# Will this change to a Trainium2 kernel pass its check?

The kernel runs 3 model parts in a row (electra, cnx2, lstm) on the 8 cores of one Trainium2 chip. It is written with Tile and Bass and kept as a source tree under src/, which a build step joins into one file. The check builds it, runs it in the instruction-level simulator with the race detector on, and compares the outputs with a reference. The source before the change passes.

## The change

~~~diff
--- a/src/lstm/config.py
+++ b/src/lstm/config.py
@@ -18,8 +18,8 @@
     "lstm_w_mdown": (None, SPLIT),
     "lstm_b_mdown": (SPLIT,),
 }
-CHUNKS = ((0, 4), (4, 4), (8, 3), (11, 1))
-BANKS = {"prepare": (5, 6), "gates": (0, 1), "proj": (2, 3), "flip": (4,), "up": (5,), "down": (6,)}
+CHUNKS = ((0, 4), (4, 4), (8, 2), (10, 2))
+BANKS = {"prepare": (5, 6), "gates": (0, 1), "proj": (2, 3), "flip": (4,), "up": (5,), "down": (6, 6, 0, 1)}
 def slot(kt):
     j, t = divmod(kt, 3)
     return (2 * j + t, 0) if t < 2 else (2 * j, 1)
--- a/src/lstm/tail.py
+++ b/src/lstm/tail.py
@@ -50,13 +50,9 @@
     yield
     for m in range(HT):
         up(env, i, m)
-        if n > 32:
-            env.exchange.gather(t("hall")[:, :, m, :], t("hid")[:, m, :], "R p n -> S p R n")
-            yield
-    if n == 32:
-        env.exchange.gather(t("hall")[:], t("hid")[:], "R p m n -> S p R m n")
+        env.exchange.gather(t("hall")[:, :, m, :], t("hid")[:, m, :], "R p n -> S p R n")
         yield
-    ys = env.arena.turn(BANKS["down"], [n, OWN], name="ldown")
+    ys = env.arena.bank(BANKS["down"][i], [n, OWN], name="ldown")
     bias_row(env, ys[:], n, env.tile("l_bdown")[:])
     for m in range(HT):
         for r in range(8):
--- a/src/schedule.py
+++ b/src/schedule.py
@@ -46,7 +46,7 @@
     y1 = env.dram["y1"] = env.nc.dram_tensor("y1_rows", [384, 768], BF16)
     y2 = env.dram["y2"] = env.nc.dram_tensor("y2_rows", [384, 1536], BF16)
     names = ["l_xin", "l_trail", "l_rows", *(f"l_{t}_{i}" for i in range(len(CHUNKS)) for t in ("all_stats", "hin", "hall"))]
-    env.exchange.open(3 + STEPS + 1 + sum(4 if steps == 1 else 6 for _, steps in CHUNKS), [env.tile(n)[:] for n in names] + [env.dram["y0"][:, :], y1[:, :], y2[:, :]], stream="lstm")
+    env.exchange.open(3 + STEPS + 1 + 6 * len(CHUNKS), [env.tile(n)[:] for n in names] + [env.dram["y0"][:, :], y1[:, :], y2[:, :]], stream="lstm")
 def next_round(env):
     env.exchange.close()
     open_second_round(env)
~~~

## Review

The diff alters CHUNKS, BANKS, the tail's gathers and its PSUM bank choice for ldown. Starting from the tail hunk, this read asks how the tail function uses the banks, which tiles it fills, and what follows the ldown accumulation.

~~~text
$ cat -n src/lstm/tail.py | sed -n '1,80p'
1	from src.common.env import ACT, ALU
2	from src.common.norms import inverse_root
3	from src.common.pipeline import accumulate
4	from src.common.transposes import flip
5	from src.common.vectors import column
6	from src.lstm.config import BANKS, CHUNKS, EPS, HT, KT, OWN, SEQ, slot
7	from src.lstm.plan import HID
8	def tiles(env, i):
9	    return lambda name: env.tile(f"l_{name}_{i}")
10	def bias_row(env, ps, n, bias):
11	    env.nc.tensor.matmul(ps, lhsT=env.tile("ones")[0:1, :n], rhs=bias, start=True, stop=False)
12	class Projection:
13	    def __init__(self, env):
14	        self.env, self.ps = env, None
15	    def step(self, i):
16	        env, nc = self.env, self.env.nc
17	        first, steps = next(c for c in CHUNKS if c[0] <= i < sum(c))
18	        if i == first:
19	            self.ps = env.arena.turn(BANKS["proj"], [steps * SEQ, OWN], name="proj")
20	        out = self.ps[(i - first) * SEQ : (i - first + 1) * SEQ, :]
21	        bias_row(env, out, SEQ, env.tile("l_bo")[:])
22	        for kt in range(KT):
23	            q, b = slot(kt)
24	            nc.tensor.matmul(out, lhsT=env.tile("l_trail")[:, i + 1, q, b, :], rhs=env.tile("l_wo")[:, kt, :], start=False, stop=kt == KT - 1)
25	def up(env, i, m):
26	    nc, t, n, w, cols = env.nc, tiles(env, i), CHUNKS[i][1] * SEQ, env.tile("l_up"), env.tile("l_hid_cols")
27	    ps = env.arena.turn(BANKS["up"], [128, n], name="lup")
28	    pairs = [(w[:, kt, m * 128 : (m + 1) * 128], t("hin")[:, kt, :]) for kt in range(KT)]
29	    relu = lambda: nc.scalar.activation(t("hid")[:, m, :], ps[:], ACT.Relu, bias=column(env, "l_hid", HID, "lstm_b_mup")[:, m : m + 1])
30	    with env.pipes["side"].section(f"up_{i}_{m}") as s:
31	        full = s.fill(ps, accumulate(ps[:], pairs), [w, t("hin")])
32	        s.run("scalar", relu, [t("hid"), cols], [full], empties=[ps])
33	def tail(env, i, ps):
34	    nc, t, (first, steps) = env.nc, tiles(env, i), CHUNKS[i]
35	    n, rows = steps * SEQ, slice(first * SEQ, (first + steps) * SEQ)
36	    nc.vector.tensor_tensor(t("z")[:], ps[:], t("res")[:], ALU.add)
37	    nc.vector.bn_stats(t("stats")[:], t("z")[:])
38	    env.exchange.gather(t("all_stats")[:], t("stats")[:], "R p c -> S p R c")
39	    yield
40	    small, zn, znT, out = t("small"), t("zn"), t("znT"), t("hin")
41	    nc.vector.bn_aggr(small[:, 0:2], t("all_stats")[:].rearrange("p r c -> p (r c)"))
42	    inverse_root(env, small[:, 2:3], small[:, 1:2], EPS)
43	    nc.vector.tensor_scalar(zn[:], t("z")[:], small[:, 0:1], small[:, 2:3], op0=ALU.subtract, op1=ALU.mult)
44	    nc.vector.tensor_tensor(zn[:], zn[:], env.tile("l_g")[:n, :], ALU.mult)
45	    nc.vector.tensor_tensor(t("znb")[:], zn[:], env.tile("l_b")[:n, :], ALU.add)
46	    flip(env, znT[:, 0:1, :], [t("znb")[:, 0:128]], BANKS["flip"], nc.vector.tensor_copy)
47	    flip(env, znT[0:64, 1:2, :], [t("znb")[:, 128:192]], BANKS["flip"], nc.vector.tensor_copy)
48	    pairs = [(out[:, 0:8, :], znT[:, 0, :]), (out[:, 8:12, :], znT[0:64, 1, :])]
49	    env.exchange.send(pairs, out[:], repeat="R (b u) n -> S (R u) b n", sizes={"u": 16})
50	    yield
51	    for m in range(HT):
52	        up(env, i, m)
53	        if n > 32:
54	            env.exchange.gather(t("hall")[:, :, m, :], t("hid")[:, m, :], "R p n -> S p R n")
55	            yield
56	    if n == 32:
57	        env.exchange.gather(t("hall")[:], t("hid")[:], "R p m n -> S p R m n")
58	        yield
59	    ys = env.arena.turn(BANKS["down"], [n, OWN], name="ldown")
60	    bias_row(env, ys[:], n, env.tile("l_bdown")[:])
61	    for m in range(HT):
62	        for r in range(8):
63	            nc.tensor.matmul(ys[:], lhsT=t("hall")[:, r, m, :], rhs=env.tile("l_down")[:, HT * r + m, :], start=False, stop=(m, r) == (HT - 1, 7))
64	        if m < HT - 1:
65	            yield
66	    nc.vector.tensor_tensor(t("y")[:], ys[:], t("z")[:], ALU.add)
67	    if i == len(CHUNKS) - 1:
68	        env.exchange.gather(env.tile("l_rows")[:], t("y")[:], "R p c -> S p R c")
69	        nc.sync.dma_start(out=env.outs[2][rows, :].rearrange("p (r c) -> p r c", r=8), in_=env.tile("l_rows")[:])
70	        return
71	    every = env.dram["y2"]
72	    env.exchange.gather(every[rows, :].rearrange("p (r c) -> p r c", r=8), t("y")[:], "R p c -> S p R c")
73	    yield
74	    nc.sync.dma_start(out=env.outs[2][rows, :], in_=every[rows, :])
~~~

The diff takes ldown by env.arena.bank(BANKS["down"][i]) instead of the turn at line 59, and the tail lines show the accumulation yielding between m values at line 65. This asks where bank, turn, CHUNKS, BANKS and slots of these banks are defined and used in src.

~~~text
$ grep -rnE 'arena\.(bank|turn)|def (bank|turn)|CHUNKS|BANKS|tail\(|flip\(|weave|bank\(' src
src/electra/chain.py:4:from src.common.weave import run_all
src/electra/project.py:11:        flip(env, xT[:, :, t * 128 : (t + 1) * 128], [x[:, t, k * 128 : (k + 1) * 128] for k in range(K)], PROJECT["flip"], copy)
src/electra/project.py:15:    ps = env.arena.turn(PROJECT["qk"], [128, part.cols], name="qk")
src/electra/project.py:22:    ps = env.arena.bank(PROJECT["v"], [128, KEYS, 64], name="v")
src/electra/rows.py:14:    flip(env, t("mixT")[:], [got[:, k * 128 : (k + 1) * 128] for k in range(K)], part.banks["flip"], nc.vector.tensor_copy)
src/electra/rows.py:15:    ps = env.arena.bank(part.banks["out"], [128, K, n], name="out")
src/electra/rows.py:31:    ps = env.arena.turn(part.banks["up"], [128, GROUP, n], name="up")
src/electra/rows.py:45:    ps, last = env.arena.bank(part.banks["down"], [128, K, n], name="down"), (KH - 1, K - 1)
src/electra/attend.py:7:        ps = env.arena.turn(part.banks["scores"], [128, 2, 512], name="scores")
src/electra/attend.py:14:    row = env.arena.bank(part.banks["row"], [1, part.tiles, 128], name="maxrow")
src/electra/attend.py:22:        ps = env.arena.turn(part.banks["keys"], [128, part.cols], name="keys")
src/electra/attend.py:31:        ps = env.arena.turn(part.banks["mix"], [n, 4, 65], name="mix")
src/electra/load.py:32:    flip(env, b_up[:].unsqueeze(1), [env.tile("e_bup_rows")[:]], PROJECT["vectors"], env.nc.vector.tensor_copy)
src/electra/emit.py:11:    flip(env, y[:].rearrange("p (k c) -> p k c", c=128), [yT[:, k, :] for k in range(K)], (5, 6), nc.scalar.copy)
src/cnx2/config.py:16:BANKS = {"prepare": (5, 6), "piece": (0, 1, 2), "sums": (3, 4), "up": (0, 1, 2), "total": 3, "down": (0, 1, 2, 3, 4)}
src/cnx2/mlp.py:1:from src.cnx2.config import BANKS, CT, HALO, HIDDEN, HT, OWN, PADDED, PIECES, POS, WIN
src/cnx2/mlp.py:15:    ps = [env.arena.turn(BANKS["up"], [128, 8, OWN], name="up") for _ in range(HT)]
src/cnx2/mlp.py:37:    ps = env.arena.bank(BANKS["total"], [128, 8 * HT], name="total")
src/cnx2/mlp.py:52:        banks = [env.arena.turn(BANKS["down"], [128, n], name="down") for _ in piece]
src/cnx2/conv.py:1:from src.cnx2.config import BANKS, EPS, OWN, PIECES, TAPS
src/cnx2/conv.py:5:    return ColumnNorm(env, f"c_n_{b}", BANKS["sums"], chan(env, f"g_a{b}"), EPS)
src/cnx2/conv.py:9:    u = env.arena.turn(BANKS["piece"], [128, len(piece), OWN], name="conv")
src/cnx2/fold.py:1:from src.cnx2.config import BANKS, CT, HALO, OWN, PIECES
src/cnx2/fold.py:8:    ps = env.arena.turn(BANKS["piece"], [128, len(piece), got.shape[3]], name="fold")
src/cnx2/load.py:1:from src.cnx2.config import BANKS, CHANNEL, CT, HALO, HID, POS, TAPS
src/cnx2/load.py:24:    vectors.turn(env, "c_chan", BANKS["prepare"])
src/cnx2/load.py:26:    vectors.turn(env, "c_hid", BANKS["prepare"])
src/cnx2/load.py:36:    vectors.add_through(env, hid(env, f"b_up{b}"), env.tile(f"c_up_{b}"), chan(env, f"b_a{b}", "bf"), BANKS["prepare"])
src/cnx2/emit.py:4:from src.lstm.config import CHUNKS, OWN as UNITS, SEQ
src/cnx2/emit.py:14:    flip(env, rows[:].rearrange("p (k c) -> p k c", c=128), [y[:, k, :] for k in range(CT)], (5, 6), nc.scalar.copy)
src/cnx2/emit.py:19:    for i, (first, steps) in enumerate(CHUNKS):
src/schedule.py:13:from src.common.weave import Side
src/schedule.py:22:from src.lstm.config import CHUNKS, SHARDS as L_SHARDS, STEPS
src/schedule.py:48:    names = ["l_xin", "l_trail", "l_rows", *(f"l_{t}_{i}" for i in range(len(CHUNKS)) for t in ("all_stats", "hin", "hall"))]
src/schedule.py:49:    env.exchange.open(3 + STEPS + 1 + sum(4 if steps == 1 else 6 for _, steps in CHUNKS), [env.tile(n)[:] for n in names] + [env.dram["y0"][:, :], y1[:, :], y2[:, :]], stream="lstm")
src/common/arena.py:5:BANKS = 8
src/common/arena.py:40:    def bank(self, at, shape, dtype=F32, name="bank"):
src/common/arena.py:41:        assert at * BANK_BYTES + width(shape, dtype) <= BANKS * BANK_BYTES
src/common/arena.py:45:            self.lasting[key] = self.bank(at, shape, dtype, name=key)
src/common/arena.py:50:    def turn(self, banks, shape, dtype=F32, name="turn"):
(74 lines in all)
~~~

The grep placed bank and turn in src/common/arena.py at lines 40 and 50, and showed other users of banks 5, 6, 0 and 1 by number. This asks how a bank tile waits for the previous tile in that bank.

~~~text
$ cat -n src/common/arena.py | sed -n '1,62p'
1	import concourse.bass as bass
2	from src.common.env import BF16, F32
3	SBUF_BYTES = 207 * 1024
4	BANK_BYTES = 2048
5	BANKS = 8
6	SIZE = {BF16: 2, F32: 4}
7	def width(shape, dtype):
8	    n = SIZE[dtype]
9	    for d in shape[1:]:
10	        n *= d
11	    return -(-n // 32) * 32
12	def lay_out(plan, order):
13	    at = {stage: i for i, stage in enumerate(order)}
14	    placed, offsets = [], {}
15	    for name, (shape, dtype, first, last) in sorted(plan.items(), key=lambda kv: (-width(*kv[1][:2]), kv[0])):
16	        a, b, w = at[first], at[last], width(shape, dtype)
17	        assert a <= b, name
18	        busy = sorted((lo, hi) for lo, hi, c, d in placed if not (d < a or b < c))
19	        spot = 0
20	        for lo, hi in busy:
21	            if spot + w <= lo:
22	                break
23	            spot = max(spot, hi)
24	        offsets[name] = spot
25	        placed.append((spot, spot + w, a, b))
26	        assert spot + w <= SBUF_BYTES, f"{name}: SBUF is full at {spot + w}"
27	    return offsets, max(hi for _, hi, _, _ in placed)
28	class Arena:
29	    def __init__(self, tc, stack, plan, order):
30	        self.plan, self.tiles, self.lasting = plan, {}, {}
31	        self.offsets, self.used = lay_out(plan, order)
32	        self.sbuf = stack.enter_context(tc.tile_pool(name="arena", bufs=1))
33	        self.psum = stack.enter_context(tc.tile_pool(name="banks", bufs=1, space=bass.MemoryType.PSUM))
34	        self.turns = {}
35	    def tile(self, name):
36	        if name not in self.tiles:
37	            shape, dtype, _, _ = self.plan[name]
38	            self.tiles[name] = self.sbuf.tile(list(shape), dtype, name=name, tag=name, offset=self.offsets[name])
39	        return self.tiles[name]
40	    def bank(self, at, shape, dtype=F32, name="bank"):
41	        assert at * BANK_BYTES + width(shape, dtype) <= BANKS * BANK_BYTES
42	        return self.psum.tile(list(shape), dtype, name=f"{name}_{at}", tag=f"{name}_{at}_{self.count()}", offset=at * BANK_BYTES)
43	    def fixed(self, key, at, shape, dtype=F32):
44	        if key not in self.lasting:
45	            self.lasting[key] = self.bank(at, shape, dtype, name=key)
46	        return self.lasting[key]
47	    def count(self):
48	        self.turns["n"] = self.turns.get("n", 0) + 1
49	        return self.turns["n"]
50	    def turn(self, banks, shape, dtype=F32, name="turn"):
51	        k = self.turns[banks] = self.turns.get(banks, -1) + 1
52	        return self.bank(banks[k % len(banks)], shape, dtype, name)
~~~

The first grep was cut at 40 lines, so the lstm users of CHUNKS and BANKS were not all shown. This asks which lines of src/lstm use BANKS, CHUNKS, tail, pipes or the exchange.

~~~text
$ grep -rnE 'BANKS|CHUNKS|tail\(|arena\.|exchange\.|pipes|Side|side' src/lstm
src/lstm/recur.py:2:from src.lstm.config import BANKS, GATES, GROUPS, KT, SEQ, WIDE, XK, slot
src/lstm/recur.py:8:    env.exchange.gather(out, env.tile("l_hT")[:, i % 2, :], "R (q u) c -> S (R u) q c", sizes={"u": 16})
src/lstm/recur.py:13:    ps = env.arena.turn(BANKS["gates"], [128, GATES, WIDE], name="gates")
src/lstm/chain.py:6:from src.lstm.config import CHUNKS, STEPS
src/lstm/chain.py:8:    side, projection = env.side, tail.Projection(env)
src/lstm/chain.py:10:    side.finish("electra b")
src/lstm/chain.py:12:    side.finish("lstm prepare")
src/lstm/chain.py:13:    side.add("cnx2 emit", emit.emit(env))
src/lstm/chain.py:14:    side.add("electra emit b", e_emit.emit(env, SECOND))
src/lstm/chain.py:15:    side.add("unpack", emit.unpack(env))
src/lstm/chain.py:17:    side.go("unpack")
src/lstm/chain.py:18:    names = [f"tail {c}" for c in range(len(CHUNKS))]
src/lstm/chain.py:22:        side.go("unpack", 1)
src/lstm/chain.py:27:            for c, (first, steps) in enumerate(CHUNKS):
src/lstm/chain.py:29:                    side.add(names[c], tail.tail(env, c, projection.ps))
src/lstm/chain.py:31:            side.go("cnx2 emit" if i < 2 else "electra emit b")
src/lstm/chain.py:32:        warm(env, 1 if any(n in side.stages for n in names) else 6)
src/lstm/chain.py:33:        side.share(names, 2)
src/lstm/chain.py:36:    side.add(names[-1], tail.tail(env, len(CHUNKS) - 1, projection.ps))
src/lstm/chain.py:37:    side.race()
src/lstm/config.py:21:CHUNKS = ((0, 4), (4, 4), (8, 3), (11, 1))
src/lstm/config.py:22:BANKS = {"prepare": (5, 6), "gates": (0, 1), "proj": (2, 3), "flip": (4,), "up": (5,), "down": (6,)}
src/lstm/tail.py:6:from src.lstm.config import BANKS, CHUNKS, EPS, HT, KT, OWN, SEQ, slot
src/lstm/tail.py:17:        first, steps = next(c for c in CHUNKS if c[0] <= i < sum(c))
src/lstm/tail.py:19:            self.ps = env.arena.turn(BANKS["proj"], [steps * SEQ, OWN], name="proj")
src/lstm/tail.py:26:    nc, t, n, w, cols = env.nc, tiles(env, i), CHUNKS[i][1] * SEQ, env.tile("l_up"), env.tile("l_hid_cols")
src/lstm/tail.py:27:    ps = env.arena.turn(BANKS["up"], [128, n], name="lup")
src/lstm/tail.py:30:    with env.pipes["side"].section(f"up_{i}_{m}") as s:
src/lstm/tail.py:33:def tail(env, i, ps):
src/lstm/tail.py:34:    nc, t, (first, steps) = env.nc, tiles(env, i), CHUNKS[i]
src/lstm/tail.py:38:    env.exchange.gather(t("all_stats")[:], t("stats")[:], "R p c -> S p R c")
src/lstm/tail.py:46:    flip(env, znT[:, 0:1, :], [t("znb")[:, 0:128]], BANKS["flip"], nc.vector.tensor_copy)
src/lstm/tail.py:47:    flip(env, znT[0:64, 1:2, :], [t("znb")[:, 128:192]], BANKS["flip"], nc.vector.tensor_copy)
src/lstm/tail.py:49:    env.exchange.send(pairs, out[:], repeat="R (b u) n -> S (R u) b n", sizes={"u": 16})
src/lstm/tail.py:54:            env.exchange.gather(t("hall")[:, :, m, :], t("hid")[:, m, :], "R p n -> S p R n")
src/lstm/tail.py:57:        env.exchange.gather(t("hall")[:], t("hid")[:], "R p m n -> S p R m n")
src/lstm/tail.py:59:    ys = env.arena.turn(BANKS["down"], [n, OWN], name="ldown")
src/lstm/tail.py:67:    if i == len(CHUNKS) - 1:
src/lstm/tail.py:68:        env.exchange.gather(env.tile("l_rows")[:], t("y")[:], "R p c -> S p R c")
src/lstm/tail.py:72:    env.exchange.gather(every[rows, :].rearrange("p (r c) -> p r c", r=8), t("y")[:], "R p c -> S p R c")
(45 lines in all)
~~~

The arena lines show that a PSUM tile gets a new tag at a fixed offset, so reuse of a bank is left to Tile's release rules, and the lstm grep showed chain.py driving tails on a side queue beside gates in banks 0 and 1. This asks when tail 2 and tail 3 start and run against the recurrence.

~~~text
$ cat -n src/lstm/chain.py | sed -n '1,45p'
1	from src.cnx2 import emit
2	from src.common.warm import warm
3	from src.electra import emit as e_emit
4	from src.electra.config import SECOND
5	from src.lstm import recur, tail
6	from src.lstm.config import CHUNKS, STEPS
7	def run(env):
8	    side, projection = env.side, tail.Projection(env)
9	    emit.hand_over(env)
10	    side.finish("electra b")
11	    env.stream.advance("l_xin")
12	    side.finish("lstm prepare")
13	    side.add("cnx2 emit", emit.emit(env))
14	    side.add("electra emit b", e_emit.emit(env, SECOND))
15	    side.add("unpack", emit.unpack(env))
16	    warm(env, 6)
17	    side.go("unpack")
18	    names = [f"tail {c}" for c in range(len(CHUNKS))]
19	    ps = recur.drive(env, 0)
20	    for i in range(STEPS):
21	        recur.step(env, i, ps)
22	        side.go("unpack", 1)
23	        if i + 1 < STEPS:
24	            ps = recur.drive(env, i + 1)
25	        if i > 0:
26	            projection.step(i - 1)
27	            for c, (first, steps) in enumerate(CHUNKS):
28	                if first + steps == i:
29	                    side.add(names[c], tail.tail(env, c, projection.ps))
30	        if i in (0, 1, 2, 3):
31	            side.go("cnx2 emit" if i < 2 else "electra emit b")
32	        warm(env, 1 if any(n in side.stages for n in names) else 6)
33	        side.share(names, 2)
34	    warm(env, 6)
35	    projection.step(STEPS - 1)
36	    side.add(names[-1], tail.tail(env, len(CHUNKS) - 1, projection.ps))
37	    side.race()
~~~

The chain.py lines drive tails through env.side, which schedule.py line 13 imports as Side from src/common/weave.py. This asks for the bodies of Side, go, share, race and finish in that file.

~~~text
$ grep -rnE . src/common/weave.py
1:DONE = object()
2:def run_all(stage):
3:    for _ in stage:
4:        pass
5:class Side:
6:    def __init__(self):
7:        self.stages = {}
8:    def add(self, name, stage):
9:        assert name not in self.stages, name
10:        self.stages[name] = stage
11:    def go(self, name, quanta=1):
12:        for _ in range(quanta):
13:            if name not in self.stages:
14:                return
15:            if next(self.stages[name], DONE) is DONE:
16:                del self.stages[name]
17:    def finish(self, *names):
18:        for name in names:
19:            while name in self.stages:
20:                self.go(name)
21:    def share(self, names, quanta):
22:        for name in names:
23:            while quanta and name in self.stages:
24:                self.go(name)
25:                quanta -= 1
26:    def race(self):
27:        while self.stages:
28:            for name in reversed([*self.stages]):
29:                self.go(name)
~~~

weave.py lines 21-29 give the first live tail two quanta per step, then race resumes stages last added first, so tails 2 and 3 interleave; three hazards stand: banks 0, 1, 5 and 6, the exchange count, and SBUF lifetimes. The tail imports HID from src/lstm/plan.py: what shapes and stage ranges do the per-chunk tiles and l_rows get?

~~~text
$ cat -n src/lstm/plan.py | sed -n '1,70p'
1	from src.common.env import BF16, F32
2	from src.common.vectors import rows_plan
3	from src.lstm.config import CHUNKS, GATES, HT, KT, MINE, OWN, SEQ, STEPS, WIDE, XK
4	HID = [("lstm_b_mup", 1)]
5	PLAN = rows_plan("l_hid", HID, MINE, "c_load", "l_tail")
6	PLAN |= {
7	    "l_xin": ([128, 8, XK, 48], BF16, "c_fold_1", "l_recur"),
8	    "l_x": ([128, XK, 384], BF16, "c_fold_1", "l_recur"),
9	    "l_in": ([128, XK, GATES, OWN], BF16, "c_load", "l_recur"),
10	    "l_in2": ([128, XK, GATES, OWN], BF16, "c_load", "c_fold_1"),
11	    "l_back": ([128, KT, GATES, OWN], BF16, "c_load", "l_recur"),
12	    "l_bin": ([1, GATES, OWN], BF16, "c_load", "l_recur"),
13	    "l_wo": ([128, KT, OWN], BF16, "c_load", "l_tail"),
14	    "l_bo": ([1, OWN], BF16, "c_load", "l_tail"),
15	    "l_up": ([128, KT, MINE], BF16, "c_load", "l_tail"),
16	    "l_down": ([128, 8 * HT, OWN], BF16, "c_load", "l_tail"),
17	    "l_bdown": ([1, OWN], BF16, "c_load", "l_tail"),
18	    "l_g": ([128, OWN], BF16, "c_load", "l_tail"),
19	    "l_b": ([128, OWN], BF16, "c_load", "l_tail"),
20	    "l_c0": ([128, WIDE], BF16, "c_load", "c_fold_1"),
21	    "l_gc": ([128, 2, WIDE], F32, "c_load", "l_recur"),
22	    "l_h": ([128, 64], BF16, "c_load", "l_recur"),
23	    "l_hT": ([128, 2, 64], BF16, "c_load", "l_recur"),
24	    "l_trail": ([128, STEPS + 1, 8, 2, SEQ], BF16, "c_fold_1", "l_tail"),
25	    "l_act": ([128, 3, WIDE], F32, "l_recur", "l_recur"),
26	    "l_tmp": ([128, 3, WIDE], F32, "l_recur", "l_recur"),
27	}
28	for i, (_, steps) in enumerate(CHUNKS):
29	    n = steps * SEQ
30	    PLAN |= {
31	        f"l_res_{i}": ([n, OWN], BF16, "c_fold_1", "l_tail"),
32	        f"l_z_{i}": ([n, OWN], F32, "l_recur", "l_tail"),
33	        f"l_stats_{i}": ([n, 6], F32, "l_recur", "l_tail"),
34	        f"l_all_stats_{i}": ([n, 8, 6], F32, "c_fold_1", "l_tail"),
35	        f"l_small_{i}": ([n, 4], F32, "l_recur", "l_tail"),
36	        f"l_zn_{i}": ([n, OWN], F32, "l_recur", "l_tail"),
37	        f"l_znb_{i}": ([n, OWN], BF16, "l_recur", "l_tail"),
38	        f"l_znT_{i}": ([128, 2, n], BF16, "l_recur", "l_tail"),
39	        f"l_hin_{i}": ([128, KT, n], BF16, "c_fold_1", "l_tail"),
40	        f"l_hid_{i}": ([128, HT, n], BF16, "l_recur", "l_tail"),
41	        f"l_hall_{i}": ([128, 8, HT, n], BF16, "c_fold_1", "l_tail"),
42	        f"l_y_{i}": ([n, OWN], BF16, "l_recur", "l_tail"),
43	    }
44	PLAN[f"l_rows"] = ([CHUNKS[-1][1] * SEQ, 8, OWN], BF16, "c_fold_1", "l_tail")
45	STAGES = ["l_recur", "l_tail"]
~~~

The tail lines send every cross-core copy through env.exchange, whose opening count the diff rewrites in src/schedule.py. This asks which files define the exchange's open, gather, send and close, and where warm, fixed and the section pipe are defined.

~~~text
$ grep -rnE 'def (open|gather|send|close|advance|warm|section|fill|run|flip)\(|class (Exchange|Stream|Pipe|Section)|\.fixed\(|pipes\[|pipes =|Pipe\(' src
src/electra/chain.py:16:def run(env):
src/electra/rows.py:35:    with env.pipes[part.pipe].section(f"up_{part.name}_{g}") as s:
src/electra/attend.py:39:def send(env, part):
src/cnx2/chain.py:14:def fill(env, stage, b):
src/cnx2/chain.py:30:def run(env):
src/cnx2/mlp.py:16:    with env.pipes["chain"].section(f"up_{b}") as s:
src/cnx2/mlp.py:53:        with env.pipes["chain"].section(f"down_{b}_{piece[0]}") as s:
src/schedule.py:54:def run(env, stack):
src/schedule.py:60:    env.pipes = {name: Pipeline(env, name) for name in ("chain", "side")}
src/common/warm.py:5:def warm(env, n, cols=512):
src/common/warm.py:6:    nc, ps = env.nc, env.arena.fixed("junk", JUNK_BANK, [128, 512], F32)
src/common/warm.py:10:    ps, ones = env.arena.fixed("junk", JUNK_BANK, [128, 512], F32), env.tile("ones")
src/common/warm.py:13:    nc, ps, tick = env.nc, env.arena.fixed("junk", JUNK_BANK, [128, 512], F32), env.tile("tick")
src/common/stream.py:8:class Stream:
src/common/stream.py:37:    def advance(self, key):
src/common/transposes.py:2:def flip(env, out, blocks, banks, copy, rows=None):
src/common/exchange.py:3:class Exchange:
src/common/exchange.py:6:    def open(self, sems, landings, stream=None):
src/common/exchange.py:9:    def close(self):
src/common/exchange.py:13:    def send(self, pairs, landing, **pattern):
src/common/exchange.py:19:    def gather(self, out, in_, pattern, landing=None, **how):
src/common/pipeline.py:3:class Section:
src/common/pipeline.py:21:    def fill(self, ps, matmuls, tiles, signal=True, after=()):
src/common/pipeline.py:28:    def run(self, engine, thunk, tiles, after=(), empties=(), signal=True):
src/common/pipeline.py:42:class Pipeline:
src/common/pipeline.py:47:    def section(self, name):
src/lstm/recur.py:6:def send(env, i):
src/lstm/chain.py:7:def run(env):
src/lstm/tail.py:30:    with env.pipes["side"].section(f"up_{i}_{m}") as s:
~~~

plan.py answers for the shapes: per-chunk tiles and l_rows follow CHUNKS, the per-chunk landing tiles and l_rows hold from c_fold_1 to l_tail, and by arena.py lines 7-11 the widths of znT, hin, hid and hall scale with n while tiles with n as first dimension keep theirs; for those four the 64-row pair adds up to the old 96 plus 32. The grep placed open, gather and send in src/common/exchange.py: how are the semaphores counted and ordered?

~~~text
$ cat -n src/common/exchange.py | sed -n '1,40p'
1	from contextlib import ExitStack
2	from src.common.env import GROUPS
3	class Exchange:
4	    def __init__(self, env):
5	        self.env, self.stack, self.round, self.taken = env, None, None, 0
6	    def open(self, sems, landings, stream=None):
7	        self.stack, self.taken = ExitStack(), 0
8	        self.round = self.stack.enter_context(self.env.tc.collective(replica_groups=GROUPS, shared_outs=landings, sems=sems, stream=stream))
9	    def close(self):
10	        assert self.taken == len(self.round.sems), (self.taken, len(self.round.sems))
11	        self.stack.close()
12	        self.round = None
13	    def send(self, pairs, landing, **pattern):
14	        sem, total = self.round.sems[self.taken], 0
15	        self.taken += 1
16	        for out, in_ in pairs:
17	            total += self.round.remote_dma_broadcast_einops(out, in_, remote_sem=sem, **pattern)
18	        self.round.wait_inc(sem, total, acquire=[landing])
19	    def gather(self, out, in_, pattern, landing=None, **how):
20	        self.send([(out, in_)], out if landing is None else landing, repeat=pattern, **how)
21	    def scatter(self, out, in_, pattern, landing=None, **how):
22	        self.send([(out, in_)], out if landing is None else landing, rearrange=pattern, **how)
~~~

The same grep placed Section and Pipeline, which tail.py line 30 uses for each up block, in src/common/pipeline.py. With tails 2 and 3 interleaved on bank 5, this asks in which order the fills and the relus are issued and what each waits for.

~~~text
$ cat -n src/common/pipeline.py | sed -n '1,70p'
1	from collections import defaultdict
2	from contextlib import contextmanager
3	class Section:
4	    def __init__(self, env, semaphores):
5	        self.env, self.sems, self.counts = env, semaphores, dict.fromkeys(semaphores, 0)
6	        self.touched = defaultdict(dict)
7	        self.emptied, self.waited, self.last = {}, {}, None
8	    def _wait(self, engine, after):
9	        queue = getattr(self.env.nc, engine)
10	        for sem, value in after:
11	            if self.waited.get((engine, id(sem)), 0) < value:
12	                queue.wait_ge(sem, value)
13	                self.waited[engine, id(sem)] = value
14	    def _signal(self, engine, inst):
15	        self.counts[engine] += 1
16	        inst.then_inc(self.sems[engine], 1)
17	        return self.sems[engine], self.counts[engine]
18	    def _touch(self, engine, tiles):
19	        for t in tiles:
20	            self.touched[engine][t.name] = t
21	    def fill(self, ps, matmuls, tiles, signal=True, after=()):
22	        self._wait("tensor", [*after, *self.emptied.pop(ps.name, ())])
23	        for out, lhsT, rhs, start, stop in matmuls:
24	            inst = self.env.nc.tensor.matmul(out, lhsT=lhsT, rhs=rhs, start=start, stop=stop)
25	        self._touch("tensor", [ps, *tiles])
26	        self.last = None if signal else inst
27	        return self._signal("tensor", inst) if signal else None
28	    def run(self, engine, thunk, tiles, after=(), empties=(), signal=True):
29	        self._wait(engine, after)
30	        inst = thunk()
31	        self._touch(engine, [*tiles, *empties])
32	        if not signal:
33	            return None
34	        token = self._signal(engine, inst)
35	        for ps in empties:
36	            self.emptied.setdefault(ps.name, []).append(token)
37	        return token
38	    def done(self):
39	        if self.last is not None:
40	            self._signal("tensor", self.last)
41	        return {(self.sems[e], self.counts[e]): [t[:] for t in tiles.values()] for e, tiles in self.touched.items()}
42	class Pipeline:
43	    def __init__(self, env, name):
44	        self.env, self.name = env, name
45	        self.sems = {engine: env.tc.alloc_semaphore(f"{name}_{engine}") for engine in ("tensor", "scalar", "vector")}
46	    @contextmanager
47	    def section(self, name):
48	        done = {}
49	        with self.env.tc.tile_critical(name=f"{self.name}_{name}", done=done):
50	            section = Section(self.env, self.sems)
51	            yield section
52	            done |= section.done()
53	def accumulate(out, pairs):
54	    return [(out, lhsT, rhs, k == 0, k == len(pairs) - 1) for k, (lhsT, rhs) in enumerate(pairs)]
~~~

exchange.py takes one fresh semaphore per send, and close asserts the taken count; each up section of a tail issues its fill and relu whole. The earlier grep showed src/cnx2/emit.py line 19 looping over CHUNKS, whose last two entries the diff changes. This asks whether that loop places residual rows correctly for bounds 256 to 320 and 320 to 384.

~~~text
$ cat -n src/cnx2/emit.py | sed -n '1,45p'
1	import concourse.bass as bass
2	from src.cnx2.config import CT, OWN
3	from src.common.transposes import flip
4	from src.lstm.config import CHUNKS, OWN as UNITS, SEQ
5	def hand_over(env):
6	    env.exchange.gather(env.tile("l_xin")[:], env.tile("c_y")[:], "R p k c -> S p R k c")
7	def unpack(env):
8	    x = env.tile("l_x")[:].rearrange("p k (r c) -> p k r c", c=OWN)
9	    for r in range(8):
10	        env.nc.vector.tensor_copy(x[:, :, r, :], env.tile("l_xin")[:, r, :, :])
11	        yield
12	def emit(env):
13	    nc, y, rows, every = env.nc, env.tile("c_y"), env.tile("c_rows"), env.dram["y1"]
14	    flip(env, rows[:].rearrange("p (k c) -> p k c", c=128), [y[:, k, :] for k in range(CT)], (5, 6), nc.scalar.copy)
15	    env.exchange.gather(every[:, :], rows[:], "R p c -> S (R p) c")
16	    yield
17	    nc.sync.dma_start(out=env.outs[1][:, :], in_=every[:, :])
18	    cols = bass.ds(env.ranks["sync"] % 4 * UNITS, UNITS)
19	    for i, (first, steps) in enumerate(CHUNKS):
20	        nc.sync.dma_start(out=env.tile(f"l_res_{i}")[:], in_=every[first * SEQ : (first + steps) * SEQ, cols])
21	    yield
~~~

Tails 2 and 3 now take banks 0 and 1 after the gates tiles that recur.py line 13 places there by turn. This asks who reads a gates tile, and whether the last reads precede the down products in program order with no later gates tile in either bank.

~~~text
$ cat -n src/lstm/recur.py | sed -n '1,55p'
1	from src.common.env import ACT, ALU
2	from src.lstm.config import BANKS, GATES, GROUPS, KT, SEQ, WIDE, XK, slot
3	def share_first(env):
4	    env.nc.vector.transpose(env.tile("l_hT")[:, 0, :], env.tile("l_h")[:])
5	    send(env, 0)
6	def send(env, i):
7	    out = env.tile("l_trail")[:, i].rearrange("p q b s -> p q (b s)")
8	    env.exchange.gather(out, env.tile("l_hT")[:, i % 2, :], "R (q u) c -> S (R u) q c", sizes={"u": 16})
9	def spots(ps):
10	    return [(ps[SEQ * j : SEQ * (j + 1)], slice(WIDE * j, WIDE * (j + 1))) for j in range(GROUPS)]
11	def drive(env, i):
12	    nc, x, w_in, b_in = env.nc, env.tile("l_x"), env.tile("l_in"), env.tile("l_bin")
13	    ps = env.arena.turn(BANKS["gates"], [128, GATES, WIDE], name="gates")
14	    for out, cols in spots(ps):
15	        nc.tensor.matmul(out, lhsT=env.tile("ones")[0:1, :SEQ], rhs=b_in[:, :, cols], start=True, stop=False)
16	    for k in range(XK):
17	        for out, cols in spots(ps):
18	            nc.tensor.matmul(out, lhsT=x[:, k, i * SEQ : (i + 1) * SEQ], rhs=w_in[:, k, :, cols], start=False, stop=False)
19	    return ps
20	def step(env, i, ps):
21	    nc, trail, back = env.nc, env.tile("l_trail"), env.tile("l_back")
22	    for kt in range(KT):
23	        q, b = slot(kt)
24	        for out, cols in spots(ps):
25	            nc.tensor.matmul(out, lhsT=trail[:, i, q, b, :], rhs=back[:, kt, :, cols], start=False, stop=kt == KT - 1)
26	    act, gc, tmp, h, hT = (env.tile(f"l_{n}") for n in ("act", "gc", "tmp", "h", "hT"))
27	    nc.scalar.activation(act[:, 0:2], ps[:, 0:2], ACT.Sigmoid)
28	    nc.scalar.activation(gc[:, 0], ps[:, 2], ACT.Tanh)
29	    nc.scalar.activation(act[:, 2], ps[:, 3], ACT.Sigmoid)
30	    nc.vector.tensor_tensor(tmp[:, 0:2], act[:, 0:2], gc[:], ALU.mult)
31	    nc.vector.tensor_tensor(gc[:, 1], tmp[:, 0], tmp[:, 1], ALU.add)
32	    nc.scalar.activation(tmp[:, 2], gc[:, 1], ACT.Tanh)
33	    nc.vector.tensor_tensor(h[:, :WIDE], act[:, 2], tmp[:, 2], ALU.mult)
34	    nc.vector.transpose(hT[:, (i + 1) % 2, :], h[:])
35	    send(env, i + 1)
~~~

recur.py shows gates tiles written by tensor matmuls and read by scalar activations in step, and chain.py puts the last step before race. emit.py loads each residual by CHUNKS bounds. No lines were read of Tile's own bank release or of final SBUF offsets, so both stay open. Does the check on the changed kernel confirm that it passes?

## Verdict

1. The change makes the last two chunks 64 rows each, gathers hall per m, and places ldown in banks 6, 6, 0 and 1.
2. Bounds: emit.py 19-20, plan.py 28-44 and tail.py 35 derive from CHUNKS; chain.py 27-29 adds tail 2 at i=10 before projection.step(10) replaces ps, and line 36 adds tail 3.
3. Order: a tail takes nine quanta (eight for the last). weave.py 21-25 gives two per step, so tail 0 ends at i=8 before tail 1 takes bank 6; tail 1 is at seven after i=11. race resumes tail 3, then tail 2, and their down products interleave m by m. One shared bank would be a cycle risk there; banks 0 and 1 keep them apart.
4. Gates: recur.py 13 and 22-29 use banks 0 and 1, and chain.py 20-24 ends those uses before race. Release between overlapping tiles lies in Tile and was not read; likely ordered.
5. Bank 5: tail.py 27-32 issues fill and relu in one section before any yield, so interleaving does not hold it.
6. Semaphores: each tail sends 1+1+3+1=6, matching 6*len(CHUNKS); exchange.py 14-18 gives each send its own semaphore.
7. SBUF: the widths of znT, hin, hid and hall scale with n, and 96+32=64+64; final offsets from lay_out were not computed, so this stays open but likely fits.
8. The bank hazard weighs most and comes out closed apart from Tile's release: passes.

Forecast: passes.

## The check

~~~text
tile_stack_electra_cnx2_lstm.py: 37 modules, 1341 lines
Relative error of output 0 in the simulator: 2.749e-03
Relative error of output 1 in the simulator: 4.247e-03
Relative error of output 2 in the simulator: 5.148e-03
1 passed
~~~

## What the pass rests on

The check passed with all three outputs in tolerance. The separate banks 0 and 1 for the interleaved down products of tails 2 and 3 look decisive, but Tile's release rule was not read. This asks where the library defines overlapping tile placement, slot waits and release.

~~~text
$ grep -rnE 'overlap|tile slot|def release|waiting for tile|released|offset=' lib/concourse/tile.py
(library or docs, not printed)
~~~

That grep of lib/concourse/tile.py did not show how a slot is awaited. This asks which library or docs lines speak of tile slots, offsets and releases in a pool.

~~~text
$ grep -rnE 'tile slot|offset: int|implicit.* release|releases? .*tile|[Ss]lots? .*(wait|free|releas)|offset=.*tag' docs
(library or docs, not printed)
~~~

The grep pointed, among others, to docs/trainium-docs/programming-models/02-tile.md lines 48 to 50 and 206: tiles placed with offset= may overlap with waits still added, and, on an engine that a manual-schedule region orders, an instruction whose pool slot is freed by nothing but later work of its own engine ends the compile in a deadlock message. This asks exactly what an overlapping tile's first write waits for and what using the earlier tile afterwards causes.

~~~text
$ cat -n docs/trainium-docs/programming-models/02-tile.md | sed -n '36,60p'
(library or docs, not printed)
~~~

The page answered: the first write to a tile placed with offset= is held back until the last use of every tile that was written before on those bytes. This takes away the separate bank for tail 3 alone. Does the build then refuse a cycle of waits?

The separate banks 0 and 1 guard the down products of tails 2 and 3, which race interleaves (weave.py lines 26-29). Tail 3 reaches ldown first and yields after m=0 with its accumulation unfinished. If tail 2 then places ldown on the same bank 0, its bias_row matmul must wait for the last use of tail 3's tile. That last use follows tail 3's remaining matmuls, which stand behind that bias_row in the tensor engine's written order. Neither can go on, so Tile's scheduler should report a deadlock at the build.

~~~diff
--- a/src/lstm/config.py
+++ b/src/lstm/config.py
@@ -19,7 +19,7 @@
     "lstm_b_mdown": (SPLIT,),
 }
 CHUNKS = ((0, 4), (4, 4), (8, 2), (10, 2))
-BANKS = {"prepare": (5, 6), "gates": (0, 1), "proj": (2, 3), "flip": (4,), "up": (5,), "down": (6, 6, 0, 1)}
+BANKS = {"prepare": (5, 6), "gates": (0, 1), "proj": (2, 3), "flip": (4,), "up": (5,), "down": (6, 6, 0, 0)}
 def slot(kt):
     j, t = divmod(kt, 3)
     return (2 * j + t, 0) if t < 2 else (2 * j, 1)
~~~

Deadlock at the build: Tile's scheduler stops because tail 2's first ldown matmul on bank 0 waits for the slot of tail 3's ldown, freed only by later tensor matmuls and the vector add after them.

~~~text
tile_stack_electra_cnx2_lstm.py: 37 modules, 1341 lines
E   concourse.bass_interp.DeadlockException: Deadlock detected!
E   Tile ldown_0_3871 (needed by I-3872, InstMatmult from src/lstm/tail.py:11) is waiting for a slot of tag 'ldown_0_145' of pool 'banks' (bufs=1); live tiles on the bytes of that tag's free slots: ldown_0_3861.
E   If tiles on the same bytes must be live at the same time, give one of them other bytes, for example with offset= or a larger ring window.
Core 0 deadlocked waiting for tile slot ldown_0_3871 (space=PSUM, bytes=262144, tag=Some("ldown_0_145_banks_98")) in I-3872
(cores stuck: [0]; every core's waits and its program are in check.log)
1 failed
~~~

## Why

Side.race in src/common/weave.py resumes tail 3 before tail 2. With hall gathered per m in both, they reach ldown in the same round and yield between m values (src/lstm/tail.py), so their matmuls interleave. By docs/trainium-docs/programming-models/02-tile.md, the first write to a tile placed with offset= is held until earlier-written tiles on those bytes are last used. With banks 0 and 1 the changed kernel passed; with bank 0 for both, the only difference, Tile's scheduler stopped the build: tail 2's bias_row matmul (tail.py:11) waited for tail 3's live ldown, whose remaining matmuls are written after it. In these runs, ldown tiles sharing a bank held where one tail's accumulation was issued whole before the next tail's first ldown matmul, and failed where that matmul came between the other's matmuls.

Read before the verdict: src/lstm/tail.py:1-80, src/common/arena.py:1-62, src/lstm/chain.py:1-45, src/lstm/plan.py:1-70, src/common/exchange.py:1-40, src/common/pipeline.py:1-70, src/cnx2/emit.py:1-45, src/lstm/recur.py:1-55.
